# Will this change to a Trainium2 kernel pass its check?

The kernel runs 3 model parts in a row (internlm, longf, tinymoe) on the 8 cores of one Trainium2 chip. It is written with Tile and Bass and kept as a source tree under src/, which a build step joins into one file. The check builds it, runs it in the instruction-level simulator with the race detector on, and compares the outputs with a reference. The source before the change passes.

## The change

~~~diff
--- a/src/schedule.py
+++ b/src/schedule.py
@@ -161,7 +161,8 @@
         return {
             "load_small": lambda: self.load(loads3.small_loads(k, p)),
             "load_lift": lambda x, *which: self.load(loads3.lift_loads(k, p, x, which or (0, 1))),
-            "load_lower": lambda x, *which: self.load(loads3.lower_loads(k, p, x, which or (0, 1))),
+            "load_pieces": lambda x, n, *which: self.load(loads3.fine_loads(k, p, x, n, which)),
+            "load_lower": lambda x: self.load(loads3.lower_loads(k, p, x)),
             "widen_gain": lambda: k.nc.scalar.copy(p.gain[:], p.gain_raw[:]),
             "flip3": lambda: tokens3.flip_tokens(k, p, self.two),
             "scales": lambda: tokens3.scales(k, p),
--- a/src/score.py
+++ b/src/score.py
@@ -60,6 +60,7 @@
 finish = step("finish")
 load_lift = step("load_lift")
 load_lower = step("load_lower")
+load_pieces = step("load_pieces")
 INTERNLM = (
     spread_gain(), wake(20), scale(0), flip(0), stats(0), load_biases(), load_rows(),
     project(0, 0), project(0, 1), scale(1), flip(1), stats(1), scale(2), project(0, 2), project(0, 3), turn(0), load_w_o(), stats(2),
@@ -68,29 +69,30 @@
     project(2, 0), project(2, 1), flip_heads(1), flip_weights(0), flip(3), weigh(1), mix(0), project(2, 2), scale(4),
     project(2, 3), turn(2), stats(4), late_consts(),
     project(3, 0), flip_heads(2), flip_weights(1), project(3, 1), mix(1), weigh(2), flip(4), project(3, 2), project(3, 3),
-    turn(3), flip_weights(2), project(4, 0), flip_heads(3), mix(2), weigh(3), project(4, 1), project(4, 2), project(4, 3),
-    flip_weights(3), turn(4), mix(3), flip_heads(4), begin_weights(4), near_out(1), near_out(2), end_weights(4), near_out(3),
+    turn(3), flip_weights(2), project(4, 0), flip_heads(3), mix(2), mark_sent(11),
+    load_pieces(0, 0, 0, after=11), weigh(3), project(4, 1), project(4, 2), project(4, 3), flip_weights(3), turn(4), mix(3),
+    mark_sent(12), load_pieces(0, 0, 1, after=12), flip_heads(4), begin_weights(4), near_out(1),
+    mark_sent(13), load_pieces(0, 0, 2, after=13), near_out(2), mark_sent(14), load_pieces(0, 0, 3, after=14), end_weights(4),
+    near_out(3), mark_sent(15), load_pieces(0, 0, 4, 5, after=15),
 )
 CROSSING = (
     links(0), near_consts(), flip2(0), project2(0), flip2(1), flip_heads2(0), project2(1), flip2(2), mark(1),
-    load_lift(0, 0, after=1), flip_heads2(1), project2(2), flip_weights(4), flip_heads2(2),
+    load_lift(0, 1, after=1), flip_heads2(1), project2(2), flip_weights(4), flip_heads2(2),
 )
 LONGF = (
     near_attend(0), mix(4), near_attend(1), near(0), warm(2), near_attend(2), near_attend(3),
-    flip_rows(), weigh2(0), mark(2), load_lift(0, 1, after=2), load_lift(1, after=2),
-    weigh2(1), near_out(4),
+    flip_rows(), weigh2(0), mark(2), load_lift(1, after=2), weigh2(1), near_out(4),
     near(1), far_out(3), near(2), far_out(2), near(3), near(4), near(5), near(6),
     flip2(3), project2(3), load_small(),
     near(7), mark_sent(3), load_lower(0, after=3), load_lift(2), flip_heads2(3), far_out(4), far_out(0), near_out(0),
-    far_out(1), links(1),
-    load_own(), widen_gain(), near(8),
+    far_out(1), links(1), load_own(), widen_gain(), near(8),
 )
 TINYMOE = (
     flip3(), flip_weights2(0), mix2(0), weigh2(2), flip_weights2(1), lift(0, 0), mix2(1), lift(0, 1), flip_weights2(2),
     weigh2(3), mix2(2), lift(0, 2), lift(0, 3), flip_weights2(3), mix2(3), own(0), load_lower(1), load_lift(3),
-    load_lower(2), load_lift(4, 0), lift(1, 0), scales(), send_far(), lift(1, 1), lift(1, 2), factors(), gate(0), lift(1, 3), gate(1),
+    load_lower(2), lift(1, 0), scales(), send_far(), lift(1, 1), lift(1, 2), factors(), gate(0), lift(1, 3), gate(1),
     spread_norm(0), spread_norm(1), lower(0), lift(2, 0), lift(2, 1), own(1), lift(2, 2), lift(2, 3), own(2), mark_sent(6),
-    load_lift(4, 1, after=6), load_lower(3), load_lower(4), gate(2), lower(1), expert(3), own_lift(0), own_lift(1), own_lift(2),
+    load_lift(4, after=6), load_lower(3), load_lower(4), gate(2), lower(1), expert(3), own_lift(0), own_lift(1), own_lift(2),
     own_lower(0), own_lower(1), own_lower(2), own(3), own_lower(3), own_lower(4), own_lower(5), own(4),
     store_near(1, 2, 3, 4), store_far(), expert(4), own(5), lower(4), finish(0), own(6), own(7), finish(1), finish(2),
 )
--- a/src/tinymoe/loads.py
+++ b/src/tinymoe/loads.py
@@ -1,19 +1,25 @@
 from src.common.stream import Load
 from src.common.types import P
 PIECES = 2
+FINE = 6
 def small_loads(k, plan):
     yield Load(plan.gates, plan.gates[:], k.ins["tinymoe_gates"][:, :])
     yield Load(plan.gain_raw, plan.gain_raw[:], k.ins["tinymoe_g_m"][:].rearrange("(s p b) -> p s b", p=P, b=2), "gpsimd")
-def pieces(tile, out, src, which=range(PIECES)):
-    size = out.shape[1] // PIECES
+def pieces(tile, out, src, which, count=PIECES):
+    size = out.shape[1] // count
     for c in which:
         rows = slice(c * size, (c + 1) * size)
         yield Load(tile, out[:, rows, :], src[:, rows, :])
+def lift_matrix(k, plan, x, n):
+    tile, name = ((plan.gate[x], "gate"), (plan.up[x], "up"))[n]
+    src = k.ins[f"tinymoe_w_{name}"][x, :, :].rearrange("(s p b) n -> p s (b n)", p=P, b=2)
+    return tile, tile[:].rearrange("p (s b) n -> p s (b n)", b=2), src
 def lift_loads(k, plan, x, which):
-    for name, tile in [(("gate", plan.gate[x]), ("up", plan.up[x]))[n] for n in which]:
-        src = k.ins[f"tinymoe_w_{name}"][x, :, :].rearrange("(s p b) n -> p s (b n)", p=P, b=2)
-        yield from pieces(tile, tile[:].rearrange("p (s b) n -> p s (b n)", b=2), src)
-def lower_loads(k, plan, x, which):
+    for n in which:
+        yield from pieces(*lift_matrix(k, plan, x, n), range(PIECES))
+def fine_loads(k, plan, x, n, which):
+    yield from pieces(*lift_matrix(k, plan, x, n), which, FINE)
+def lower_loads(k, plan, x):
     tile = plan.down[x]
-    yield from pieces(tile, tile[:], k.ins["tinymoe_w_down"][x, :, :].rearrange("(s p) n -> p s n", p=P), which)
+    yield from pieces(tile, tile[:], k.ins["tinymoe_w_down"][x, :, :].rearrange("(s p) n -> p s n", p=P), range(PIECES))
 
~~~

## Review

The change moves the load of the first TinyMoE gate matrix into six fine pieces issued during the InternLM schedule. This read asks how src/schedule.py defines load, mark, mark_sent and the after argument.

~~~text
$ cat -n src/schedule.py | sed -n '1,80p'
1	from contextlib import ExitStack
2	from src import score
3	from src.common.exchange import exchange
4	from src.common.pe import keep_warm
5	from src.common.program import Program
6	from src.common.types import ENGINE, F32, P
7	from src.internlm import attention as attention1
8	from src.internlm import loads as loads1
9	from src.internlm import output as output1
10	from src.internlm import qkv as qkv1
11	from src.internlm import tokens as tokens1
12	from src.internlm.config import STEPS as STEPS1
13	from src.internlm.config import TILES as TILES1
14	from src.internlm.plan import Plan as Plan1
15	from src.longf import attention as attention2
16	from src.longf import loads as loads2
17	from src.longf import near, own
18	from src.longf import params as params2
19	from src.longf import qkv as qkv2
20	from src.longf import tokens as tokens2
21	from src.longf.plan import Plan as Plan2
22	from src.tinymoe import experts as experts3
23	from src.tinymoe import loads as loads3
24	from src.tinymoe import output as output3
25	from src.tinymoe import tokens as tokens3
26	from src.tinymoe.pipeline import Pipeline
27	from src.tinymoe.plan import Plan as Plan3
28	QUARTER = STEPS1 // 4
29	LATER_SENDS = 13
30	class Schedule:
31	    def __init__(self, k):
32	        self.k = k
33	        self.one, self.two, self.three = Plan1(k), Plan2(k), Plan3(k)
34	        self.links = ExitStack()
35	        self.link = self.mark = None
36	        self.steps = self.internlm() | self.longf() | self.tinymoe()
37	    def connect(self, outs, sends, stream=None, spare=0):
38	        self.links.close()
39	        self.link = self.links.enter_context(exchange(self.k.tc, outs, sends, stream, spare))
40	    def play(self, steps):
41	        for step in steps:
42	            self.mark = step.after
43	            self.steps[step.name](*step.numbers)
44	    def load(self, loads):
45	        self.k.stream.load(loads, self.mark)
46	    def begin(self):
47	        self.load(loads1.first_loads(self.k, self.one))
48	        self.core, self.pool_core = self.k.nc.sync.partition_id(), self.k.nc.gpsimd.partition_id()
49	        self.connect([t[:] for t in self.one.mix_all[:-1] + [self.one.y_near[i] for i in (1, 2, 3)]], 2 * TILES1 - 3, spare=LATER_SENDS)
50	    def internlm(self):
51	        k, p = self.k, self.one
52	        return {
53	            "load_w_o": lambda: self.load(loads1.output_loads(k, p, self.pool_core)),
54	            "stats": lambda i: tokens1.statistics(k, p, i, self.pool_core),
55	            "flip": lambda i: tokens1.flip_tokens(k, p, i),
56	            "spread_gain": lambda: tokens1.spread_gain(k, p),
57	            "scale": lambda i: tokens1.scale_tokens(k, p, i),
58	            "project": lambda i, q: qkv1.project(k, p, i, range(q * QUARTER, (q + 1) * QUARTER)),
59	            "turn": lambda i: qkv1.turn_heads(k, p, i),
60	            "flip_heads": lambda i: qkv1.flip_heads(k, p, i),
61	            "weigh": lambda i: attention1.weigh(k, p, i),
62	            "begin_weights": lambda i: attention1.begin_weights(k, p, i),
63	            "end_weights": lambda i: attention1.end_weights(k, p, i),
64	            "flip_weights": lambda i: attention1.flip_weights(k, p, i),
65	            "mix": lambda i: attention1.mix_values(k, self.link, p, i),
66	            "near_out": lambda i: output1.project_near(k, self.link, p, i),
67	            "far_out": lambda i: output1.project_far(k, p, i),
68	            "send_far": lambda: output1.send_far(self.link, p),
69	            "store_near": lambda *tiles: output1.store_near(k, p, tiles),
70	            "store_far": lambda: output1.store_far(k, self.link, p),
71	        }
72	    def longf(self):
73	        k, p = self.k, self.two
74	        def near_links():
75	            arrivals = (p.near_mix_all, p.near_parts, p.near_sum, self.one.mix_all[-1], self.one.y_near[4])
76	            self.connect([t[:] for t in arrivals], 5, "near")
77	        def last_links():
78	            arrivals = (p.mix_all, p.midT_all, *p.parts, self.three.parts, self.three.y_all)
79	            self.connect([*(t[:] for t in arrivals), self.one.far[:, :, :]], 8, "last")
80	        group = attention2.near_group()
~~~

The lines show load passing self.mark to k.stream.load, but not where mark and mark_sent are defined. The order of the load stream is still unseen. This search asks which files and lines of src/ hold the Stream class, its load function and the handling of marks.

~~~text
$ grep -rnE 'stream|mark' src
src/tinymoe/loads.py:1:from src.common.stream import Load
src/score.py:42:mark = step("mark")
src/score.py:43:mark_sent = step("mark_sent")
src/score.py:75:    links(0), near_consts(), flip2(0), project2(0), flip2(1), flip_heads2(0), project2(1), flip2(2), mark(1),
src/score.py:80:    flip_rows(), weigh2(0), mark(2), load_lift(0, 1, after=2), load_lift(1, after=2),
src/score.py:84:    near(7), mark_sent(3), load_lower(0, after=3), load_lift(2), flip_heads2(3), far_out(4), far_out(0), near_out(0),
src/score.py:92:    spread_norm(0), spread_norm(1), lower(0), lift(2, 0), lift(2, 1), own(1), lift(2, 2), lift(2, 3), own(2), mark_sent(6),
src/schedule.py:35:        self.link = self.mark = None
src/schedule.py:37:    def connect(self, outs, sends, stream=None, spare=0):
src/schedule.py:39:        self.link = self.links.enter_context(exchange(self.k.tc, outs, sends, stream, spare))
src/schedule.py:42:            self.mark = step.after
src/schedule.py:45:        self.k.stream.load(loads, self.mark)
src/schedule.py:110:            "mark": lambda n: k.marks.pass_by(k.nc.tensor, n),
src/schedule.py:111:            "mark_sent": lambda n: k.marks.pass_by(k.nc.gpsimd, n),
src/schedule.py:112:            "hold_sends": lambda n: k.marks.hold_sends(n),
src/internlm/loads.py:1:from src.common.stream import Load
src/common/stream.py:11:    def __init__(self, tc, marks, ring=12, soft=3):
src/common/stream.py:12:        self.tc, self.nc, self.marks, self.count = tc, tc.nc, marks, 0
src/common/stream.py:13:        self.hard = cycle([tc.alloc_semaphore(f"stream_{n}") for n in range(ring)])
src/common/stream.py:15:    def load(self, loads, mark=None):
src/common/stream.py:20:                if mark is not None:
src/common/stream.py:21:                    self.marks.hold(getattr(self.nc, group[0][1].queue), mark)
src/common/order.py:5:        self.sems[n] = self.tc.alloc_semaphore(f"mark_{n}")
src/common/exchange.py:23:def exchange(tc, outs, sends, stream=None, spare=0):
src/common/exchange.py:24:    with tc.collective(replica_groups=CHIP, shared_outs=outs, sems=sends + spare, stream=stream) as handle:
src/common/program.py:4:from src.common.stream import Stream
src/common/program.py:11:        self.marks = Marks(tc)
src/common/program.py:12:        self.stream = Stream(tc, self.marks)
src/longf/loads.py:3:from src.common.stream import Load
~~~

The grep points to src/common/stream.py, src/common/order.py and src/common/program.py for the stream and the marks. This read asks how stream.load spreads pieces over semaphores and queues and holds them.

~~~text
$ cat -n src/common/stream.py | sed -n '1,60p'
1	from dataclasses import dataclass
2	from itertools import cycle, groupby
3	from typing import Any
4	@dataclass(frozen=True)
5	class Load:
6	    tile: Any
7	    out: Any
8	    src: Any
9	    queue: str = "sync"
10	class Stream:
11	    def __init__(self, tc, marks, ring=12, soft=3):
12	        self.tc, self.nc, self.marks, self.count = tc, tc.nc, marks, 0
13	        self.hard = cycle([tc.alloc_semaphore(f"stream_{n}") for n in range(ring)])
14	        self.soft = cycle([tc.alloc_semaphore(f"soft_{n}") for n in range(soft)])
15	    def load(self, loads, mark=None):
16	        for _, group in groupby(loads, key=lambda load: id(load.tile)):
17	            group = [(next(self.soft if load.queue == "gpsimd" else self.hard), load) for load in group]
18	            self.count += 1
19	            with self.tc.tile_critical(name=f"load_{self.count}", done={(sem, 16): [load.tile] for sem, load in group}):
20	                if mark is not None:
21	                    self.marks.hold(getattr(self.nc, group[0][1].queue), mark)
22	                for sem, load in group:
23	                    getattr(self.nc, load.queue).dma_start(out=load.out, in_=load.src).then_inc(sem, 16)
~~~

The mark functions pass_by and hold live in src/common/order.py, where line 5 allocates a semaphore for each mark. This read asks on which instruction a mark increments and what a held queue waits for.

~~~text
$ cat -n src/common/order.py | sed -n '1,60p'
1	class Marks:
2	    def __init__(self, tc):
3	        self.tc, self.sems = tc, {}
4	    def pass_by(self, engine, n):
5	        self.sems[n] = self.tc.alloc_semaphore(f"mark_{n}")
6	        engine.nop().then_inc(self.sems[n], 1)
7	    def hold(self, queue, n):
8	        queue.wait_ge(self.sems[n], 1)
9	    def hold_sends(self, n):
10	        with self.tc.tile_critical(name=f"hold_{n}", done={}):
11	            self.hold(self.tc.nc.gpsimd, n)
~~~

Hazards so far: the gate tile of expert 0 may be loaded over live InternLM memory, marks 11 to 15 on gpsimd may say too little, the 12 stream semaphores may be reused in flight, and a sync wait may block. This read asks where src/tinymoe/plan.py places gate 0.

~~~text
$ cat -n src/tinymoe/plan.py | sed -n '1,60p'
1	from src.common.arena import A, B, C, D
2	from src.common.memory import GATHERED, WORK, WORK_END
3	from src.common.types import BF16, CORES, F32, P
4	from src.tinymoe.config import COLUMNS, EXPERTS, HIDDEN, HIDDEN_STEPS, SOURCE_WIDTH, STEPS, TOKENS, WIDTH
5	MATRIX = 12_288
6	PLACES = (
7	    (A, "attn1-moe", A + 2 * MATRIX, "attn2-moe"),
8	    (B, "load-moe", B + 2 * MATRIX, "crit2-moe"),
9	    (C + MATRIX, "ffn2-moe", C, "moe"),
10	    (A, "moe2", A + 2 * MATRIX, "moe2"),
11	    (B, "moe2", B + 2 * MATRIX, "moe2"),
12	)
13	class Plan:
14	    def __init__(self, k):
15	        a = k.arena
16	        self.gate, self.up, self.down = [], [], []
17	        for lift, lift_life, lower, lower_life in PLACES:
18	            self.gate.append(a.sbuf("gate", [P, STEPS, HIDDEN], BF16, lift, lift_life))
19	            self.up.append(a.sbuf("up", [P, STEPS, HIDDEN], BF16, lift + MATRIX, lift_life))
20	            self.down.append(a.sbuf("down", [P, HIDDEN_STEPS, WIDTH], BF16, lower, lower_life))
21	        s = k.area(WORK + 2048, WORK_END - 1760)
22	        self.gated = s.ring("gated", [P, HIDDEN_STEPS, TOKENS], F32, 2, "moe-moe2")
23	        self.lifted = s.ring("lifted", [P, HIDDEN_STEPS, TOKENS], F32, 2, "moe-moe2")
24	        self.hT = s.take("hT", [P, STEPS, TOKENS], BF16, "moe-moe2")
25	        self.root = s.take("root3", [P, TOKENS], F32, "moe-moe2")
26	        self.factor = s.take("factor", [P, EXPERTS, TOKENS], F32, "moe-moe2")
27	        source = SOURCE_WIDTH // P
28	        d = k.area(D + 3520, GATHERED)
29	        self.scale = d.take("scale3", [TOKENS, 1], F32, "moe")
30	        self.high = d.take("high", [TOKENS, 1], BF16, "moe")
31	        self.low = d.take("low", [TOKENS, 1], F32, "moe")
32	        self.scales = d.take("scales", [TOKENS, 2, TOKENS], BF16, "moe")
33	        self.yT = d.take("yT", [P, source, TOKENS], BF16, "moe")
34	        self.squares = d.take("squares", [P, source, TOKENS], BF16, "moe")
35	        self.hidden = k.area(D, D + 1536).ring("hidden3", [P, HIDDEN_STEPS, TOKENS], BF16, 2, "moe-moe2")
36	        self.gain_raw = s.take("gain3", [P, STEPS // 2, 2], BF16, "attn2-moe2")
37	        self.gain = s.take("gain3_wide", [P, STEPS // 2, 2], F32, "attn2-moe2")
38	        self.gates = s.take("gates", [TOKENS, EXPERTS], BF16, "attn2-moe2")
39	        s = k.area(GATHERED, GATHERED + 10_240)
40	        self.parts = s.take("parts3", [TOKENS, CORES, COLUMNS], BF16, "ffn2-out")
41	        self.y_all = s.take("y3_all", [TOKENS, CORES, COLUMNS], BF16, "ffn2-out")
42	        self.total = s.take("total3", [TOKENS, COLUMNS], BF16, "ffn2-out")
43	        self.part = a.sbuf("part3", [TOKENS, WIDTH], BF16, C, "moe2-out")
~~~

The allocations go through src/common/arena.py. This read asks how a life is used and what the arena checks when two tiles share bytes.

~~~text
$ cat -n src/common/arena.py | sed -n '1,60p'
1	from math import prod
2	from src.common.types import BYTES
3	SLOT = 36_864
4	A, B, C, D = (n * SLOT for n in range(4))
5	SMALL = 4 * SLOT
6	END = 212_800
7	BANK = 2048
8	PHASES = ("load", "attn1", "proj1", "attn2", "crit2", "ffn2", "moe", "moe2", "out")
9	def size_of(shape, dtype):
10	    return -(-prod(shape[1:]) * BYTES[dtype] // 32) * 32
11	class Arena:
12	    def __init__(self, tc, stack):
13	        self.pool = stack.enter_context(tc.sbuf_pool(name="arena", bufs=1))
14	        self.banks = stack.enter_context(tc.psum_pool(name="banks", bufs=1))
15	        self.spots = []
16	        self.count = 0
17	    def fresh(self, name):
18	        self.count += 1
19	        return f"{name}_{self.count}"
20	    def claim(self, name, at, size, life):
21	        first, last = (PHASES.index(x) for x in (life.split("-") * 2)[:2])
22	        assert at % 32 == 0 and at + size <= END, (name, at, size)
23	        for other, lo, hi, since, until in self.spots:
24	            clash = at < hi and lo < at + size and first <= until and since <= last
25	            assert not clash, f"{name} and {other} share bytes"
26	        self.spots.append((name, at, at + size, first, last))
27	    def put(self, name, shape, dtype, at):
28	        label = self.fresh(name)
29	        return self.pool.tile(list(shape), dtype, name=label, tag=label, offset=at)
30	    def sbuf(self, name, shape, dtype, at, life):
31	        self.claim(name, at, size_of(shape, dtype), life)
32	        return self.put(name, shape, dtype, at)
33	    def psum(self, name, shape, dtype, bank):
34	        assert bank + -(-prod(shape[1:]) * BYTES[dtype] // BANK) <= 8, name
35	        label = self.fresh(name)
36	        return self.banks.tile(list(shape), dtype, name=label, tag=label, offset=bank * BANK)
37	class Area:
38	    def __init__(self, arena, start, end):
39	        self.arena, self.at, self.end = arena, start, end
40	    def _room(self, name, shape, dtype, count=1):
41	        at = self.at
42	        self.at += size_of(shape, dtype) * count
43	        assert self.at <= self.end, f"{name} ends at {self.at}, past {self.end}"
44	        return at
45	    def take(self, name, shape, dtype, life):
46	        return self.arena.sbuf(name, shape, dtype, self._room(name, shape, dtype), life)
47	    def ring(self, name, shape, dtype, count, life):
48	        return Ring(self.arena, name, shape, dtype, self._room(name, shape, dtype, count), count, life)
49	class Banks:
50	    def __init__(self, arena, banks, width=1):
51	        self.arena, self.places, self.turn = arena, banks[::width], 0
52	    def take(self, name, shape, dtype):
53	        bank = self.places[self.turn % len(self.places)]
54	        self.turn += 1
55	        return self.arena.psum(name, shape, dtype, bank)
56	class Ring:
57	    def __init__(self, arena, name, shape, dtype, at, count, life):
58	        self.arena, self.name, self.shape, self.dtype, self.at, self.count, self.turn = arena, name, list(shape), dtype, at, count, 0
59	        self.size = size_of(shape, dtype)
60	        arena.claim(name, at, self.size * count, life)
~~~

Some InternLM tiles, such as those that near_out reads, live while the new loads are issued. This read asks at which offsets src/internlm/plan.py places them.

~~~text
$ cat -n src/internlm/plan.py | sed -n '1,70p'
1	from src.common.arena import A, B, C, D, Ring
2	from src.common.memory import GATHERED, WORK, WORK_END, X_OWN, Y_ALL
3	from src.common.types import BF16, CORES, F32, P
4	from src.internlm.config import ANGLE_PARTS, CHUNKS, FAR_COLUMNS, HEAD, NEAR_COLUMNS, PACK, QUERIES, STEPS, TILES, TURNED, WEIGHTS, WIDTH
5	class Plan:
6	    def __init__(self, k):
7	        a = k.arena
8	        tiles = range(TILES)
9	        self.x = [a.sbuf("x", [P, WIDTH], BF16, C + 4096 * i, "load-attn1") for i in tiles]
10	        size, at, self.w = STEPS // CHUNKS, C + 20_480, []
11	        for c in range(CHUNKS):
12	            self.w.append([])
13	            for name, width in WEIGHTS:
14	                self.w[c].append(a.sbuf(name, [P, size, width], BF16, at, "load-attn1"))
15	                at += size * width * 2
16	        self.xT = Ring(a, "xT", [P, STEPS, P], BF16, D, 2, "attn1")
17	        self.mix_all = [a.sbuf("mix_all", [P, CORES, QUERIES, P], BF16, GATHERED + 4096 * i, "load-proj1") for i in tiles]
18	        s = k.area(D + 28_672, D + 36_864)
19	        self.w_near = s.take("w_near", [P, CORES, QUERIES, NEAR_COLUMNS], BF16, "load-proj1")
20	        self.w_far = s.take("w_far", [P, CORES, QUERIES, FAR_COLUMNS], BF16, "load-proj1")
21	        self.y = Ring(a, "y", [P, NEAR_COLUMNS], BF16, B + 24_576, 3, "proj1-attn2")
22	        s = k.area(X_OWN, Y_ALL)
23	        self.x_near = s.take("x_near", [P, TILES, NEAR_COLUMNS], BF16, "load-proj1")
24	        self.x_far = s.take("x_far", [P, TILES, FAR_COLUMNS], BF16, "load-proj1")
25	        self.y_near = {
26	            i: a.sbuf("y_near", [P, CORES, NEAR_COLUMNS], BF16, Y_ALL + 1536 * (i - 1), "load-attn2") for i in tiles if i
27	        }
28	        self.y_far = a.sbuf("y_far", [P, PACK], BF16, Y_ALL + 6144, "load-attn2")
29	        self.far = k.nc.dram_tensor("far", [CORES, P, PACK], BF16)
30	        self.junk = Ring(a, "junk", [P, WIDTH], BF16, A + 24_576, 1, "load-attn1")
31	        self.xg = Ring(a, "xg", [P, WIDTH], BF16, A + 28_672, 2, "load-attn1")
32	        self.gain = a.sbuf("gain", [P, WIDTH], BF16, B + 25_600, "load-attn1")
33	        self.gain_row = a.sbuf("gain_row", [1, WIDTH], BF16, B + 29_696, "load")
34	        s = k.area(WORK, WORK_END)
35	        self.angles = [
36	            [s.take(name, [P, len(part), HEAD // 2], BF16, "load-attn1") for name in ("cos", "sin")] for part in ANGLE_PARTS
37	        ]
38	        self.root = s.take("root", [P, TILES], F32, "load-attn1")
39	        self.mean_square = s.take("mean_square", [P, TILES], F32, "load-attn1")
40	        self.raw = s.ring("raw", [P, TURNED, HEAD], BF16, 1, "attn1")
41	        self.qk = s.ring("qk", [P, TURNED, HEAD], BF16, 1, "attn1")
42	        self.part = s.ring("part", [P, 2, TURNED, HEAD], BF16, 1, "attn1")
43	        self.qkT = s.take("qkT", [P, TILES, TURNED, P], BF16, "attn1")
44	        self.v = s.take("v", [P, TILES, HEAD], BF16, "attn1")
45	        self.weights = s.ring("weights", [P, TILES, P], BF16, 2, "attn1")
46	        self.weightsT = s.ring("weightsT", [P, TILES, QUERIES, P], BF16, 1, "attn1")
47	        self.small = s.ring("small", [P, 4, QUERIES], F32, 4, "attn1")
48	        self.mix = s.ring("mix", [P, QUERIES, P], BF16, 3, "attn1")
49	        self.scaled, self.flipped, self.projected, self.heads, self.scored, self.weighted = {}, {}, {}, {}, {}, {}
50	    def angles_of(self, i):
51	        part = next(n for n, tiles in enumerate(ANGLE_PARTS) if i in tiles)
52	        return [t[:, i - ANGLE_PARTS[part][0], :] for t in self.angles[part]]
~~~

Gate 0 lies from A to A plus 12288 with a claimed life from attn1 to moe, and junk begins at A plus 24576. The users of the sync queue, which a hold on mark 11 to 15 now delays, are not known yet. This search asks which lines of src/ place work on sync or SP, and which size constants divide by six.

~~~text
$ grep -rnE '\.sync|"sync"|ENGINE\.SP|gpsimd|dma_start|^(STEPS|HIDDEN|HIDDEN_STEPS|TILES|WIDTH|CHUNKS|SOURCE_WIDTH|MATRIX|P|WORK|WEIGHTS2|EARLY|LATE|GATHERED|X_OWN|Y_ALL|BIASES).*=' src
src/tinymoe/tokens.py:24:    nc.gpsimd.tensor_tensor(plan.scale[:], plan.scale[:], k.consts.half[:TOKENS, :], ALU.pow)
src/tinymoe/config.py:2:WIDTH = 1536
src/tinymoe/config.py:3:SOURCE_WIDTH = 768
src/tinymoe/config.py:5:HIDDEN = 512
src/tinymoe/config.py:6:STEPS = WIDTH // 128
src/tinymoe/config.py:7:HIDDEN_STEPS = HIDDEN // 128
src/tinymoe/output.py:15:    k.nc.sync.dma_start(out=columns[:, 0, :], in_=plan.total[:])
src/tinymoe/output.py:16:    k.nc.sync.dma_start(out=columns[:, 1:, :], in_=plan.y_all[:, 1:, :])
src/tinymoe/plan.py:5:MATRIX = 12_288
src/tinymoe/plan.py:6:PLACES = (
src/tinymoe/loads.py:3:PIECES = 2
src/tinymoe/loads.py:6:    yield Load(plan.gain_raw, plan.gain_raw[:], k.ins["tinymoe_g_m"][:].rearrange("(s p b) -> p s b", p=P, b=2), "gpsimd")
src/schedule.py:29:LATER_SENDS = 13
src/schedule.py:48:        self.core, self.pool_core = self.k.nc.sync.partition_id(), self.k.nc.gpsimd.partition_id()
src/schedule.py:111:            "mark_sent": lambda n: k.marks.pass_by(k.nc.gpsimd, n),
src/schedule.py:157:                ENGINE.SP,
src/internlm/tokens.py:25:    k.nc.gpsimd.tensor_copy(plan.x_near[:, i, :], plan.x[i][:, near_columns(core)])
src/internlm/tokens.py:26:    k.nc.gpsimd.tensor_copy(plan.x_far[:, i, :], plan.x[i][:, far_columns(core)])
src/internlm/config.py:2:WIDTH = 2048
src/internlm/config.py:3:TILES = TOKENS // 128
src/internlm/config.py:8:STEPS = WIDTH // 128
src/internlm/config.py:12:CHUNKS = 2
src/internlm/config.py:17:PACK = TILES * FAR_COLUMNS + NEAR_COLUMNS
src/internlm/output.py:32:            k.nc.sync.dma_start(out=rows, in_=plan.y_near[i][:].rearrange("t r c -> t (r c)"))
src/internlm/output.py:40:        k.nc.sync.dma_start(out=out[:, READ : READ + FAR_COLUMNS].rearrange("(i p) c -> p i c", p=P), in_=own)
src/internlm/output.py:41:        k.nc.sync.dma_start(out=out[0:P, 0:NEAR_COLUMNS], in_=own_first(plan))
src/internlm/output.py:44:            k.nc.sync.dma_start(out=rows, in_=far[:, :, i * FAR_COLUMNS : (i + 1) * FAR_COLUMNS])
src/internlm/output.py:45:        k.nc.sync.dma_start(out=others(out[0:P, :], 0, NEAR_COLUMNS), in_=far[:, :, TILES * FAR_COLUMNS :])
src/internlm/output.py:46:    link.collect([plan.landed], store, ENGINE.SP)
src/internlm/loads.py:28:        yield Load(tile, tile[:], src, "gpsimd")
src/common/first.py:22:    for rank, _ in arms(tc, ENGINE.SP):
src/common/arena.py:8:PHASES = ("load", "attn1", "proj1", "attn2", "crit2", "ffn2", "moe", "moe2", "out")
src/common/stream.py:9:    queue: str = "sync"
src/common/stream.py:17:            group = [(next(self.soft if load.queue == "gpsimd" else self.hard), load) for load in group]
src/common/stream.py:23:                    getattr(self.nc, load.queue).dma_start(out=load.out, in_=load.src).then_inc(sem, 16)
src/common/order.py:11:            self.hold(self.tc.nc.gpsimd, n)
src/common/consts.py:4:    nc.gpsimd.affine_select(
src/common/consts.py:16:        nc.gpsimd.memset(self.ident[:], 1.0)
src/common/consts.py:18:        nc.gpsimd.memset(self.upto[:], 0.0)
src/common/consts.py:20:        nc.gpsimd.memset(self.half[:], -0.5)
(72 lines in all)
~~~

TinyMoE has 12 steps, so the s axis of 6 splits into 6 pieces of one row each. This read asks which InternLM loads use sync.

~~~text
$ cat -n src/internlm/loads.py | sed -n '1,60p'
1	from src.common.stream import Load
2	from src.common.types import P
3	from src.internlm.config import ANGLE_PARTS, CHUNKS, QUERIES, STEPS, TILES, WEIGHTS
4	from src.internlm.tokens import far_columns, near_columns
5	def projection_loads(k, plan, c):
6	    size = STEPS // CHUNKS
7	    for (name, _), tile in zip(WEIGHTS, plan.w[c]):
8	        src = k.ins[f"internlm_{name}"][:, :].rearrange("(p s) n -> p s n", s=STEPS)
9	        yield Load(tile, tile[:], src[:, c * size : (c + 1) * size, :])
10	def angle_loads(k, plan, part):
11	    rows = slice(ANGLE_PARTS[part][0] * P, (ANGLE_PARTS[part][-1] + 1) * P)
12	    for name, tile in zip(("cos", "sin"), plan.angles[part]):
13	        yield Load(tile, tile[:], k.ins[f"internlm_{name}"][rows, :].rearrange("(i p) e -> p i e", p=P))
14	def first_loads(k, plan):
15	    x = [Load(plan.x[i], plan.x[i][:], k.ins["internlm_x"][i * P : (i + 1) * P, :]) for i in range(TILES)]
16	    yield Load(plan.gain_row, plan.gain_row[:], k.ins["internlm_g_a"][:].unsqueeze(0), "scalar")
17	    yield x[0]
18	    yield from projection_loads(k, plan, 0)
19	    yield x[1]
20	    yield from angle_loads(k, plan, 0)
21	    yield from projection_loads(k, plan, 1)
22	    yield x[2]
23	    yield from angle_loads(k, plan, 1)
24	    yield from x[3:]
25	def output_loads(k, plan, core):
26	    for tile, columns in ((plan.w_near, near_columns(core)), (plan.w_far, far_columns(core))):
27	        src = k.ins["internlm_w_o"][:, columns].rearrange("(r g p) n -> p r g n", g=QUERIES, p=P)
28	        yield Load(tile, tile[:], src, "gpsimd")
~~~

The heads, bias and row loads precede the new holds in the score. This read asks which queue src/longf/loads.py gives them and which tiles they fill.

~~~text
$ cat -n src/longf/loads.py | sed -n '1,60p'
1	import concourse.bass as bass
2	from src.common.first import arms
3	from src.common.stream import Load
4	from src.common.types import ENGINE, P
5	from src.longf.config import HALF, HEAD, HEADS, NORMS, OWN, ROW_DOWN, ROW_NORMS, ROW_O, ROW_QKV, WORKERS
6	from src.longf.tokens import rows_of
7	HEAD_COLUMNS = HEADS * HEAD
8	def by_step(src):
9	    return src.rearrange("(s p) n -> p s n", p=P)
10	def head_loads(k, plan, core):
11	    mine = bass.ds((core % WORKERS) * HEAD_COLUMNS, HEAD_COLUMNS)
12	    for n, name in enumerate("qkv"):
13	        columns = slice(n * HEAD_COLUMNS, (n + 1) * HEAD_COLUMNS)
14	        yield Load(plan.w_qkv, plan.w_qkv[:, :, columns], by_step(k.ins[f"longf_w_{name}"][:, mine]), "gpsimd")
15	def bias_loads(k, plan, core):
16	    k.nc.gpsimd.memset(plan.rows[ROW_QKV : ROW_QKV + 1, 3 * HEAD_COLUMNS :], 0.0)
17	    mine = bass.ds((core % WORKERS) * HEAD_COLUMNS, HEAD_COLUMNS)
18	    for n, name in enumerate("qkv"):
19	        columns = slice(n * HEAD_COLUMNS, (n + 1) * HEAD_COLUMNS)
20	        yield Load(plan.rows, plan.rows[ROW_QKV : ROW_QKV + 1, columns], k.ins[f"longf_b_{name}"][mine].unsqueeze(0))
21	    for row, name in ((ROW_O, "b_o"), (ROW_DOWN, "b_down"), *((ROW_NORMS + n, name) for n, name in enumerate(NORMS))):
22	        yield Load(plan.rows, plan.rows[row : row + 1, :], k.ins[f"longf_{name}"][:].unsqueeze(0))
23	    yield Load(plan.b_up, plan.b_up[:], k.ins["longf_b_up"][:].rearrange("(s p) -> s p", p=P))
24	def row_loads(k, plan):
25	    for name in ("w_o", "w_up", "w_down"):
26	        tile = getattr(plan, name)
27	        yield Load(tile, tile[:], by_step(k.ins[f"longf_{name}"][:, :]))
28	def load_own_rows(k, plan, before):
29	    for rank, _ in arms(k.tc, ENGINE.SP):
30	        tile, first = divmod(rank * OWN, P)
31	        rows = rows_of(before, tile)[first : first + OWN, :]
32	        for h in range(2):
33	            k.nc.sync.dma_start(out=plan.x_own[h * OWN : (h + 1) * OWN, :], in_=rows[:, h * HALF : (h + 1) * HALF])
~~~

Sends go through src/common/exchange.py, and marks 11 to 15 sit on gpsimd, likely behind sends. The project_near step gates mark_sent 13 to 15 in the new score. This read asks what src/internlm/output.py sends in near_out.

~~~text
$ cat -n src/internlm/output.py | sed -n '1,50p'
1	from src.common.evac import copy
2	from src.common.first import on_first
3	from src.common.pe import chain
4	from src.common.types import CORES, ENGINE, F32, P
5	from src.internlm.config import FAR_COLUMNS, NEAR_COLUMNS, QUERIES, READ, TILES
6	def project_columns(k, banks, plan, i, w, x):
7	    out = banks.take("proj", [P, x.shape[-1]], F32)
8	    heads = [(plan.mix_all[i][:, r, g, :], w[:, r, g, :]) for r in range(CORES) for g in range(QUERIES)]
9	    chain(k.nc, out[:], [(k.consts.ident[:], x), *heads])
10	    return out
11	def own_far(plan, i):
12	    return plan.y_far[:, i * FAR_COLUMNS : (i + 1) * FAR_COLUMNS]
13	def own_first(plan):
14	    return plan.y_far[:, TILES * FAR_COLUMNS :]
15	def project_near(k, link, plan, i):
16	    out = project_columns(k, k.outputs, plan, i, plan.w_near, plan.x_near[:, i, :])
17	    if i == 0:
18	        copy(k.nc, "act", own_first(plan), out[:])
19	        return
20	    y = plan.y.take()
21	    copy(k.nc, "dve", y[:], out[:])
22	    link.gather(plan.y_near[i][:], y[:], "R t c -> S t R c")
23	def project_far(k, plan, i):
24	    out = project_columns(k, k.far, plan, i, plan.w_far, plan.x_far[:, i, :])
25	    copy(k.nc, "act", own_far(plan, i), out[:])
26	def send_far(link, plan):
27	    plan.landed = link.to_first([plan.far[:, :, :]], [(lambda rank: plan.far[rank, :, :], plan.y_far[:])])
28	def store_near(k, plan, tiles):
29	    def store():
30	        for i in tiles:
31	            rows = k.outs[0][i * P : (i + 1) * P, 0:READ]
32	            k.nc.sync.dma_start(out=rows, in_=plan.y_near[i][:].rearrange("t r c -> t (r c)"))
33	    on_first(k.tc, store)
34	def store_far(k, link, plan):
35	    out, far = k.outs[0], plan.far[1:, :, :].rearrange("r p c -> p r c")
36	    def others(rows, first, width):
37	        return rows[:, first + width : first + CORES * width].rearrange("t (r c) -> t r c", c=width)
38	    def store():
39	        own = plan.y_far[:, 0 : TILES * FAR_COLUMNS].rearrange("p (i c) -> p i c", i=TILES)
40	        k.nc.sync.dma_start(out=out[:, READ : READ + FAR_COLUMNS].rearrange("(i p) c -> p i c", p=P), in_=own)
41	        k.nc.sync.dma_start(out=out[0:P, 0:NEAR_COLUMNS], in_=own_first(plan))
42	        for i in range(TILES):
43	            rows = others(out[i * P : (i + 1) * P, :], READ, FAR_COLUMNS)
44	            k.nc.sync.dma_start(out=rows, in_=far[:, :, i * FAR_COLUMNS : (i + 1) * FAR_COLUMNS])
45	        k.nc.sync.dma_start(out=others(out[0:P, :], 0, NEAR_COLUMNS), in_=far[:, :, TILES * FAR_COLUMNS :])
46	    link.collect([plan.landed], store, ENGINE.SP)
~~~

x, the w chunks, angles, biases and row weights load on sync; w_near, w_far and w_qkv on gpsimd; near_out gathers over the link for every tile but 0. This read asks how run in src/schedule.py plays the score and whether a barrier orders marks.

~~~text
$ cat -n src/schedule.py | sed -n '158,215p'
158	                ENGINE.Activation,
159	            ),
160	        )
161	        return {
162	            "load_small": lambda: self.load(loads3.small_loads(k, p)),
163	            "load_lift": lambda x, *which: self.load(loads3.lift_loads(k, p, x, which or (0, 1))),
164	            "load_lower": lambda x, *which: self.load(loads3.lower_loads(k, p, x, which or (0, 1))),
165	            "widen_gain": lambda: k.nc.scalar.copy(p.gain[:], p.gain_raw[:]),
166	            "flip3": lambda: tokens3.flip_tokens(k, p, self.two),
167	            "scales": lambda: tokens3.scales(k, p),
168	            "factors": lambda: tokens3.factors(k, p),
169	            "lift": lift,
170	            "gate": gate,
171	            "lower": lower,
172	            "expert": step,
173	            "finish": lambda n: last_steps[n](),
174	        }
175	def run(tc, ins, outs, stack):
176	    with tc.manual_schedule():
177	        s = Schedule(Program(tc, ins, outs, stack))
178	        s.begin()
179	        for steps in (score.INTERNLM, score.CROSSING, score.LONGF, score.TINYMOE):
180	            s.play(steps)
181	        s.links.close()
~~~

run uses manual_schedule, so the traced order likely holds per engine. The memory and piece hazards are closed on read lines; the semaphore limit and the manual_schedule order are not. The question is what the check reports for the changed kernel.

## Verdict

1. The change loads gate 0 in six pieces on sync during InternLM, held by marks 11 to 15 on gpsimd, instead of two pieces after mark 1. Both load_lift loads of expert 4 now follow mark 6.
2. Memory: PLACES puts gate 0 at A to A plus 12288 with life attn1-moe. junk starts at A plus 24576, and Arena.claim refuses shared bytes in shared phases. The early load is inside that life.
3. Pieces: STEPS is 12, so the axis s is 6 and each of six pieces has one row; indices 0 to 5 cover the tile. Each section lists its tile in done.
4. Stream semaphores: stream.py cycles 12, and the shift changes which loads share one.
5. Blocking weighs most. run uses manual_schedule, which likely keeps traced order. Each pass_by is traced before its hold. The x, w, bias and row loads are traced ahead on sync, w_near and w_far are on gpsimd, so the sends ahead of the marks likely need nothing behind a hold. Mark 6 already held the second load of expert 4.
6. Open: the semaphore limit for five more marks and the exact manual_schedule rule were not read; both likely hold. The kernel likely passes.

Forecast: passes.

## The check

~~~text
tile_stack_internlm_longf_tinymoe.py: 39 modules, 1471 lines
Relative error of output 0 in the simulator: 3.708e-03
Relative error of output 1 in the simulator: 7.028e-03
Relative error of output 2 in the simulator: 8.210e-03
1 passed
~~~

## What the pass rests on

The kernel passed, so the pieces of gate 0 reached their readers complete, though the pass does not say by which order. stream.py line 19 lists load.tile under each semaphore of a section, and the score places these loads far ahead of lift(0, 0). The question is whether the reader's wait for the second semaphore of the section for pieces 4 and 5 carries the order.

The done dict in src/common/stream.py line 19 gives every DMA semaphore of a section the tile, so the matmuls of lift(0, 0) wait for all six pieces of gate 0. With the tile listed under piece 4 alone in the section after mark 15, Tile has no reason to make a reader wait for the semaphore of piece 5. The matmuls over steps 10 and 11 should then read the row that the sync DMA of piece 5 writes, with nothing that orders the two.

~~~diff
--- a/src/common/stream.py
+++ b/src/common/stream.py
@@ -16,7 +16,7 @@
         for _, group in groupby(loads, key=lambda load: id(load.tile)):
             group = [(next(self.soft if load.queue == "gpsimd" else self.hard), load) for load in group]
             self.count += 1
-            with self.tc.tile_critical(name=f"load_{self.count}", done={(sem, 16): [load.tile] for sem, load in group}):
+            with self.tc.tile_critical(name=f"load_{self.count}", done={(sem, 16): [load.tile] if mark != 15 or load is group[0][1] else [] for sem, load in group}):
                 if mark is not None:
                     self.marks.hold(getattr(self.nc, group[0][1].queue), mark)
                 for sem, load in group:
~~~

A data race, likely reported as RaceCondition between the sync DMA of piece 5 into gate 0 and a matmul of lift(0, 0) on the tensor engine; the numbers alone would likely still be right.

~~~text
tile_stack_internlm_longf_tinymoe.py: 39 modules, 1471 lines
E   concourse.bass_interp.WorkerRaceCondition: Worker process crashed during simulation: 1 (exit code 1), 2 (exit code 1), 3 (exit code 1), 4 (exit code 1), 5 (exit code 1), 6 (exit code 1), 7 (exit code 1), 8 (exit code 1)
E   Worker 1 raised bass_rust.RaceCondition: Single-core race (core 0)
E   READ(gate_78_188) without proper synchronization with prior op WRITE(gate_78_188) that updates stream_10 to 48, but this READ only waited on stream_10 >= 32. The prior op is SDMA packets on HWDGE queue of SP (qSPDynamicHW) engines 0,1,2,3,4,5,6,7,8,9,10,11,12,13,14,15 (#33 on engine 0).
E   Prior Instruction I-1108 :  SP DMACopy wait:S[stream_10]>=32 out=[dt.bfloat16@gate_78_188_set+5120:[[6144, 128], [1, 1024]]] in=[dt.bfloat16@tinymoe_w_gate_set+655360:[[1024, 128], [1, 1024]]] queue=qSPDynamicHW mode=Copy oob_is_err=True cce_op=AluOpType.bypass single_packet=False ant_dge_precooked=True  update:S[stream_10]+=16 layer=timed_kernel
E   Current Instruction I-5027 :  PE Ldweights in=[dt.bfloat16@gate_78_188_set+5120:[[6144, 128], [1, 128]]] tile_size=(128, 128) tile_position=(0, 0)  layer=timed_kernel
E   Prior WRITE AP: PhysicalAccessPattern(ap=[[6144, 128], [1, 1024]], offset=5120, dtype=dt.bfloat16, dynamic_ap_info=None, memref='gate_78_188', memsetref='gate_78_188_set', shape_register=None, bass_ap=None)
E   Current READ AP: PhysicalAccessPattern(ap=[[6144, 128], [1, 128]], offset=5120, dtype=dt.bfloat16, dynamic_ap_info=None, memref='gate_78_188', memsetref='gate_78_188_set', shape_register=None, bass_ap=None)
E   Shadow view of prior WRITE:498
E   Shadow view of current READ:1038
E   Prior Instruction Traceback:
E     File "test_sim_stack_internlm_longf_tinymoe.py", line 1161, in test_tile_stack_internlm_longf_tinymoe
E       _rtest()
E     File "test_sim_stack_internlm_longf_tinymoe.py", line 867, in test_tile_stack_internlm_longf_tinymoe
E       _ret = tile_stack_internlm_longf_tinymoe_kernel(tc, ins, outs)
E     File "src/main.py:11, in tile_stack_internlm_longf_tinymoe_kernel
E       schedule__run(tc, ins, outs, stack)
E     File "src/schedule.py:181, in schedule__run
E       s.play(steps)
E     File "src/schedule.py:43, in play
E       self.steps[step.name](*step.numbers)
E     File "src/schedule.py:164, in <lambda>
E       "load_pieces": lambda x, n, *which: self.load(tinymoe_loads__fine_loads(k, p, x, n, which)),
E     File "src/schedule.py:45, in load
E       self.k.stream.load(loads, self.mark)
E     File "src/common/stream.py:23, in load
E       getattr(self.nc, load.queue).dma_start(out=load.out, in_=load.src).then_inc(sem, 16)
E   Current Instruction Traceback:
E     File "test_sim_stack_internlm_longf_tinymoe.py", line 1161, in test_tile_stack_internlm_longf_tinymoe
E       _rtest()
E     File "test_sim_stack_internlm_longf_tinymoe.py", line 867, in test_tile_stack_internlm_longf_tinymoe
E       _ret = tile_stack_internlm_longf_tinymoe_kernel(tc, ins, outs)
E     File "src/main.py:11, in tile_stack_internlm_longf_tinymoe_kernel
E       schedule__run(tc, ins, outs, stack)
E     File "src/schedule.py:181, in schedule__run
E       s.play(steps)
E     File "src/schedule.py:43, in play
E       self.steps[step.name](*step.numbers)
E     File "src/schedule.py:141, in lift
E       tinymoe_experts__lift(k, p, x, quarter, sums.setdefault(x, []))
E     File "src/tinymoe/experts.py:14, in tinymoe_experts__lift
...
E     File "src/common/pe.py:6, in common_pe__chain
E       last = nc.tensor.matmul(out, lhsT=lhsT, rhs=rhs, start=start and n == 0, stop=stop and n == len(pairs) - 1)
E   caused by RuntimeError: in instruction I-5027: OpDebugInfo(OpDebugInfoData { op_name: None, tensorizer_id: None, filename: Some("tile_stack_internlm_longf_tinymoe.py"), lineno: Some(78), bass_funcname: Some("common_pe__chain"), kernel_name: Some("test_tile_stack_internlm_longf_tinymoe:timed_kernel"), 
E   (The other workers' errors are in this exception's `raised`, and on stderr.)
1 failed
~~~

## Why

Line 19 of src/common/stream.py lists load.tile under each DMA semaphore of a section, and the changed kernel, with gate 0 in six pieces on sync, passed with it. The try left the tile out under the second semaphore of the section after mark 15 and changed nothing else. The race detector then reported RaceCondition on core 0: an Ldweights of lift read gate at offset 5120, in the row of piece 5, having waited on stream_10 >= 32, while that piece's DMA raises it to 48. So that listing ordered piece 5 before this read. The runs do not isolate marks 11 to 15 or the ring of 12 semaphores. In these runs, listing a tile under every semaphore of its section passed, and leaving it out under one piece's semaphore raced on that piece.

Read before the verdict: src/schedule.py:1-80, src/common/stream.py:1-60, src/common/order.py:1-60, src/tinymoe/plan.py:1-60, src/common/arena.py:1-60, src/internlm/plan.py:1-70, src/internlm/loads.py:1-60, src/longf/loads.py:1-60, src/internlm/output.py:1-50, src/schedule.py:158-215.
